# Will this change to a Trainium2 kernel pass its check?

The kernel runs 3 model parts in a row (sana, mpt1b, qwenmoe) on the 8 cores of one Trainium2 chip. It is written with Tile and Bass and kept as a source tree under src/, which a build step joins into one file. The check builds it, runs it in the instruction-level simulator with the race detector on, and compares the outputs with a reference. The source before the change passes.

## The change

~~~diff
--- a/src/common/ln_cols.py
+++ b/src/common/ln_cols.py
@@ -74,8 +74,8 @@
     nc.vector.tensor_scalar(square, mv[:, i, 1:2], EPS[0], None, ALU.add).then_inc(v, 1)
     nc.gpsimd.wait_ge(v, 2 * (s.tiles + i) + 2)
     inverse_root_on_pool(k, b[s.tag + "r"][:, i : i + 1], square).then_inc(k.sem("mid_p"), 1)
-def scale_weight(k, s, chunks, gain):
+def scale_weight(k, engine, chunks, gain):
     for j, w in enumerate(chunks):
         g = k.buf["cols"][:, gain + j : gain + j + 1]
-        k.nc.gpsimd.tensor_scalar(w, w, g, None, ALU.mult).then_inc(k.sem("mid_g"), 1)
+        engine.tensor_scalar(w, w, g, None, ALU.mult).then_inc(k.sem("mid_g"), 1)
 
--- a/src/mpt1b/ln_mid.py
+++ b/src/mpt1b/ln_mid.py
@@ -18,8 +18,7 @@
     b = k.buf
     ln_cols.turn(k, NORM, i, b["m.zs"], b["m.h2O"][:, i, :])
     gather_rows(k, b["m.h2T"][:, i].rearrange("p (r g) f -> p r (g f)", g=2), b["m.h2O"][:, i, :], arrival(k, "mh2", i))
-def scale_weight(k):
-    for j in range(4):
-        k.nc.gpsimd.wait_ge(filled(k, f"m.up{j}"), 16)
-        ln_cols.scale_weight(k, NORM, [k.buf[f"m.up{j}"][:, c, :] for c in range(4)], G_M + 4 * j)
+def scale_weight(k, j):
+    k.nc.vector.wait_ge(filled(k, f"m.up{j}"), 16)
+    ln_cols.scale_weight(k, k.nc.vector, [k.buf[f"m.up{j}"][:, c, :] for c in range(4)], G_M + 4 * j)
 
--- a/src/sana/up.py
+++ b/src/sana/up.py
@@ -7,12 +7,12 @@
 from src.common.stream import filled
 from src.sana.config import B_M, B_UP, BIAS, BLOCKS, BROW_PARTS, CHUNKS, COLS, F_UP, G_M, UP
 from src.sana.dense import product
-from src.sana.ln_mid import NORM
 from src.sana.plan import COL_PARTS, COL_RESTS
 def clear(k):
     k.nc.vector.memset(k.buf["hidR"][:], 0.0)
 def prepare(k):
     nc, b, w = k.nc, k.buf, k.buf["sana.wup"]
+    nc.vector.wait_ge(k.free[SIDE], BIAS)
     nc.vector.tensor_copy(b["bcol"][:], b["cols"][:, B_M : B_M + CHUNKS]).then_inc(k.sem("bcol"), 1)
     nc.tensor.wait_ge(k.sem("bcol"), 1)
     nc.tensor.wait_ge(filled(k, "sana.wup"), 16 * COL_PARTS)
@@ -25,7 +25,7 @@
     nc.scalar.wait_ge(k.full[SIDE], BIAS + 1)
     nc.scalar.copy(b["bvec"][:], k.bank[SIDE][:, 0:COLS]).then_inc(k.free[SIDE], 1)
     nc.gpsimd.wait_ge(k.full[SIDE], BIAS + 1)
-    ln_cols.scale_weight(k, NORM, [w[:, c, :] for c in range(CHUNKS)], G_M)
+    ln_cols.scale_weight(k, nc.gpsimd, [w[:, c, :] for c in range(CHUNKS)], G_M)
 def step(k, t):
     nc, b, n = k.nc, k.buf, UP + t
     if t == 0:
--- a/src/schedule.py
+++ b/src/schedule.py
@@ -103,8 +103,7 @@
         else:
             alibi.load(k, t - 2)
         project.values(k, t)
-        if t == 0:
-            consts.turn_vectors(k, 1)
+    consts.turn_vectors(k, 1)
     up.prepare(k)
     k.nc.gpsimd.wait_ge(k.sem("door"), 16)
     project.query(k, 0)
@@ -171,7 +170,6 @@
     for i in range(1, 4):
         down.step(k, i)
 def mpt_attention(k):
-    m_ln_mid.scale_weight(k)
     m_ln_in.measure(k, 0)
     m_ln_in.normalize(k, 0)
     pe.warm(k, 24, 4)
@@ -184,13 +182,16 @@
         qkv.keys(k, i)
         if i:
             attend.score(k, i - 1)
+            m_ln_mid.scale_weight(k, i - 1)
         if i < 2:
             m_ln_in.turn(k, i + 1)
         qkv.values(k, i)
         qkv.turn(k, i)
         if i:
             attend.mix(k, i - 1)
+    m_ln_mid.scale_weight(k, 2)
     attend.score(k, 2)
+    m_ln_mid.scale_weight(k, 3)
     m_out.step(k, 0)
     q_rows.send_residual(k)
     attend.mix(k, 2)
~~~

## Review

The diff moves consts.turn_vectors(k, 1) after the loop in src/schedule.py, drops a scaling call at the head of mpt_attention and spreads it over four calls. This look asks what stands before and after the loop in the order of the schedule.

~~~text
$ cat -n src/schedule.py | sed -n '70,149p'
70	    stream.issue(k, loads[1:2])
71	    k.nc.gpsimd.wait_ge(k.sem("chunks"), 2)
72	    k.nc.gpsimd.wait_ge(stream.filled(k, "sana.wv"), 16 * plan.HEAD_PARTS)
73	    plan.load_rests(k)
74	    for t in (2, 3):
75	        ln_in.load(k, t, k.nc.sync)
76	    stream.issue(k, loads[2:3])
77	    out.load(k)
78	    out.add_bias(k)
79	    stream.issue(k, loads[3:])
80	def sana_attention(k):
81	    acts.use(k, acts.LOG_EXP)
82	    state.clear(k)
83	    ln_mid.clear(k)
84	    up.clear(k)
85	    ln_in.measure(k, 0)
86	    consts.cast_tables(k)
87	    ln_in.normalize(k, 0)
88	    consts.turn_vectors(k, 0)
89	    ln_in.turn(k, 0)
90	    ln_in.measure(k, 1)
91	    consts.load_vectors(k, 1)
92	    dense.load_rows(k)
93	    pe.warm(k, 20, 1)
94	    for t in range(4):
95	        project.keys(k, t)
96	        if t < 3:
97	            ln_in.normalize(k, t + 1)
98	            ln_in.turn(k, t + 1)
99	        if t == 2:
100	            ln_mid.share_means(k)
101	        if t < 2:
102	            ln_in.measure(k, t + 2)
103	        else:
104	            alibi.load(k, t - 2)
105	        project.values(k, t)
106	        if t == 0:
107	            consts.turn_vectors(k, 1)
108	    up.prepare(k)
109	    k.nc.gpsimd.wait_ge(k.sem("door"), 16)
110	    project.query(k, 0)
111	    state.gather(k)
112	    project.query(k, 1)
113	    project.turn_query(k, 0)
114	    mix.attend(k, 0)
115	    project.query(k, 2)
116	    mix.turn(k, 0)
117	    project.turn_query(k, 1)
118	    mix.attend(k, 1)
119	    project.query(k, 3)
120	    mix.turn(k, 1)
121	    project.turn_query(k, 2)
122	    mix.attend(k, 2)
123	    project.turn_query(k, 3)
124	    mix.turn(k, 2)
125	    mix.attend(k, 3)
126	    mix.turn(k, 3)
127	    ln_mid.put_means(k)
128	    alibi.make(k)
129	def sana_mlp(k):
130	    acts.use(k, acts.GELU)
131	    keys.turn(k, 0)
132	    pe.warm(k, 10, 4)
133	    out.step(k, 0)
134	    m_ln_mid.share_means(k)
135	    out.step(k, 1)
136	    ln_mid.turn(k, 0)
137	    out.share(k, 0)
138	    out.step(k, 2)
139	    ln_mid.turn(k, 1)
140	    out.share(k, 1)
141	    out.step(k, 3)
142	    ln_mid.turn(k, 2)
143	    out.share(k, 2)
144	    keys.turn(k, 1)
145	    ln_mid.turn(k, 3)
146	    out.share(k, 3)
147	    ln_mid.root(k, 0)
148	    up.step(k, 0)
149	    m_ln_mid.put_means(k)
~~~

In src/schedule.py turn_vectors(k, 1) ran at line 107 between values 0 and keys 1; the change puts it directly before up.prepare at line 108. From the name turn_vectors in the diff: which bank, copy and semaphores does it use in src/common/consts.py?

~~~text
$ cat -n src/common/consts.py | sed -n '1,80p'
1	import numpy as np
2	from src.common.arena import SIDE
3	from src.common.kit import BF, F32, P
4	from src.common.pe import flip
5	VECTORS = (
6	    (("sana_g_a", 0, 2240), ("sana_b_a", 18, 2240)),
7	    (("sana_g_m", 36, 0), ("sana_b_m", 54, 0), ("mpt1b_g_a", 72, 2048), ("mpt1b_g_m", 88, 2048), ("qwenmoe_g_a", 104, 2048)),
8	)
9	FIRST, ROWS, PARTS = (0, 36), (36, 84), (4, 11)
10	BUFFERS = {
11	    "ident": ("keep", 0, (P, P), BF),
12	    "ones": ("keep", 256, (P, P), BF),
13	    "cols": ("keep", 512, (P, 120), F32),
14	    "eps": ("keep", 992, (P, 4), F32),
15	    "vecs0": ("work", 30208, (ROWS[0], P), BF),
16	    "vecs1": ("work", 29952, (ROWS[1], P), BF),
17	    "smask": ("keep", 1120, (P, 132), BF),
18	    "delta": ("keep", 17504, (P, 16, 16), BF),
19	    "pick": ("keep", 18016, (P, 16), BF),
20	    "tables": ("work", 27808, (P, 532), F32),
21	}
22	EPS = (1e-5, 1e-6, -0.5)
23	def tables(k):
24	    heads, one = np.arange(P) // 32, np.eye(16)
25	    same = np.concatenate([heads[:, None] == heads[None, :], heads[:, None] == np.arange(4)[None, :]], axis=1)
26	    columns = [np.eye(P), same, np.tile(one.reshape(1, -1), (P, 1)), np.tile(one, (8, 1))]
27	    k.table["tables"] = k.nc.inline_tensor(np.concatenate(columns, axis=1).astype(np.float32), name="tables")
28	def fill(k):
29	    nc, b = k.nc, k.buf
30	    for part in range(2):
31	        last = nc.vector.memset(b[f"vecs{part}"][:], 0.0)
32	    last.then_inc(k.sem("const"), 1)
33	    nc.vector.memset(b["ones"][:], 1.0)
34	    for i, e in enumerate(EPS):
35	        last = nc.vector.memset(b["eps"][:, i : i + 1], e)
36	    last.then_inc(k.sem("const"), 1)
37	def load_vectors(k, part):
38	    nc, rows = k.nc, k.buf[f"vecs{part}"]
39	    nc.scalar.wait_ge(k.sem("const"), 1)
40	    for name, column, length in VECTORS[part]:
41	        row, whole, source = column - FIRST[part], length // P, k.ins[name]
42	        parts = [(rows[row : row + whole, :], source[0 : whole * P].rearrange("(k p) -> k p", p=P))]
43	        if not length:
44	            per = source.rearrange("(r f) -> r f", r=8)
45	            parts = [(rows[row + g : row + 16 : 2, :], per[:, P * g : P * (g + 1)]) for g in range(2)]
46	            for h, w in ((0, 16), (1, 8)):
47	                out = rows[row + 16 + h : row + 17 + h, :].rearrange("o (r p) -> o r p", r=8)[:, :, 0:w]
48	                parts.append((out, per[:, 256 + 16 * h : 256 + 16 * h + w].unsqueeze(0)))
49	        if length % P:
50	            parts.append((rows[row + whole : row + whole + 1, 0 : length % P], source[whole * P : length].unsqueeze(0)))
51	        for out, in_ in parts:
52	            nc.scalar.dma_start(out=out, in_=in_).then_inc(k.sem(f"vecs{part}"), 16)
53	def load_tables(k):
54	    k.nc.scalar.dma_start(out=k.buf["tables"][:], in_=k.table["tables"][:, :]).then_inc(k.sem("tables"), 16)
55	def cast_tables(k):
56	    nc, b = k.nc, k.buf
57	    nc.vector.wait_ge(k.sem("tables"), 16)
58	    at = 0
59	    for name, width in (("ident", P), ("smask", 132), ("delta", 256), ("pick", 16)):
60	        out = b[name][:].rearrange("p a c -> p (a c)") if name == "delta" else b[name][:]
61	        nc.vector.tensor_copy(out, b["tables"][:, at : at + width]).then_inc(k.sem("cast"), 1)
62	        at += width
63	def turn_vectors(k, part):
64	    nc, b = k.nc, k.buf
65	    nc.tensor.wait_ge(k.sem("cast"), 1)
66	    nc.tensor.wait_ge(k.sem(f"vecs{part}"), 16 * PARTS[part])
67	    bank, n = k.bank[SIDE][:].bitcast(BF), ROWS[part]
68	    if part:
69	        nc.tensor.wait_ge(k.free[SIDE], part)
70	    flip(nc, bank, [b[f"vecs{part}"][:, :]], b["ident"]).then_inc(k.full[SIDE], 1)
71	    nc.vector.wait_ge(k.full[SIDE], part + 1)
72	    out = b["cols"][:, FIRST[part] : FIRST[part] + n]
73	    nc.vector.tensor_copy(out, bank[:, 0:n]).then_inc(k.free[SIDE], 1)
~~~

Both sides of the move need the code of up.prepare, named in the diff. This look asks on which bank, at which counts and with which waits the bias product of src/sana/up.py works, and who reads cols there.

~~~text
$ cat -n src/sana/up.py | sed -n '1,60p'
1	from src.common import ln_cols
2	from src.common.arena import SIDE
3	from src.common.exchange import arrival
4	from src.common.kit import ACT, ALU, P
5	from src.common.outbox import post, turn_out
6	from src.common.pe import chain
7	from src.common.stream import filled
8	from src.sana.config import B_M, B_UP, BIAS, BLOCKS, BROW_PARTS, CHUNKS, COLS, F_UP, G_M, UP
9	from src.sana.dense import product
10	from src.sana.ln_mid import NORM
11	from src.sana.plan import COL_PARTS, COL_RESTS
12	def clear(k):
13	    k.nc.vector.memset(k.buf["hidR"][:], 0.0)
14	def prepare(k):
15	    nc, b, w = k.nc, k.buf, k.buf["sana.wup"]
16	    nc.vector.tensor_copy(b["bcol"][:], b["cols"][:, B_M : B_M + CHUNKS]).then_inc(k.sem("bcol"), 1)
17	    nc.tensor.wait_ge(k.sem("bcol"), 1)
18	    nc.tensor.wait_ge(filled(k, "sana.wup"), 16 * COL_PARTS)
19	    nc.tensor.wait_ge(k.sem("rest.sana.wup"), 16 * COL_RESTS)
20	    nc.tensor.wait_ge(k.sem("brow"), 16 * BROW_PARTS)
21	    nc.tensor.wait_ge(k.free[SIDE], BIAS)
22	    pairs = [(b["bcol"][:, c : c + 1].to_broadcast([P, P]), w[:, c, :]) for c in range(CHUNKS)]
23	    pairs.append((b["ones"][0:1, :], b["brow"][0:1, B_UP : B_UP + COLS]))
24	    chain(nc, k.bank[SIDE][:, 0:COLS], pairs).then_inc(k.full[SIDE], 1)
25	    nc.scalar.wait_ge(k.full[SIDE], BIAS + 1)
26	    nc.scalar.copy(b["bvec"][:], k.bank[SIDE][:, 0:COLS]).then_inc(k.free[SIDE], 1)
27	    nc.gpsimd.wait_ge(k.full[SIDE], BIAS + 1)
28	    ln_cols.scale_weight(k, NORM, [w[:, c, :] for c in range(CHUNKS)], G_M)
29	def step(k, t):
30	    nc, b, n = k.nc, k.buf, UP + t
31	    if t == 0:
32	        nc.tensor.wait_ge(k.sem("mid_g"), CHUNKS)
33	    nc.tensor.wait_ge(arrival(k, "h2", t), 32)
34	    acc = product(k, n, t, "h2T", "sana.wup", COL_PARTS)
35	    ut = b["ut"][:, t % 2, :]
36	    nc.vector.wait_ge(k.sem("mid_p"), t + 1)
37	    if t >= 2:
38	        nc.vector.wait_ge(k.sem("up_h"), t - 1)
39	    nc.vector.wait_ge(k.full[n % 4], n // 4 + 1)
40	    nc.vector.scalar_tensor_tensor(ut, acc, b["midr"][:, t : t + 1], b["bvec"][:], ALU.mult, ALU.add).then_inc(k.free[n % 4], 1)
41	    if t >= 2:
42	        m = F_UP[t - 2]
43	        nc.scalar.wait_ge(k.full[4 + m % 3], m // 3 + 1)
44	    nc.scalar.wait_ge(k.free[n % 4], n // 4 + 1)
45	    nc.scalar.activation(b["hs"][:, t % 2, 0:COLS], ut, ACT.Gelu_apprx_tanh).then_inc(k.sem("up_h"), 1)
46	def turn(k, t):
47	    nc, b = k.nc, k.buf
48	    m = F_UP[t]
49	    nc.tensor.wait_ge(k.sem("up_h"), t + 1)
50	    bank = turn_out(k, m, b["hs"][:, t % 2, :], BLOCKS)
51	    nc.vector.wait_ge(k.full[4 + m % 3], m // 3 + 1)
52	    nc.vector.tensor_copy(b["hidO"][:, t, :], bank[:, 0:256])
53	    nc.vector.tensor_copy(b["hidR"][0:24, t, :], bank[0:24, 256:384]).then_inc(k.free[4 + m % 3], 1)
54	    nc.gpsimd.wait_ge(k.free[4 + m % 3], m // 3 + 1)
55	    post(k, b["hidT"], b["hidO"], b["hidR"], "hid", t)
56	def wait_input(k, engine):
57	    for t in range(4):
58	        engine.wait_ge(arrival(k, "h2", t), 32)
~~~

In src/common/consts.py lines 67-73 flip vecs1 into k.bank[SIDE], wait for a free count equal to part, and copy to cols on vector; src/sana/up.py 16-21 reads cols and waits for BIAS. Which lines of src use SIDE or BIAS, and what is the value of BIAS?

~~~text
$ grep -rnE '\bSIDE\b|\bBIAS\b|bank\[7\]|free\[7\]|full\[7\]' src
src/mpt1b/down.py:1:from src.common.arena import SIDE
src/mpt1b/down.py:34:    total = k.bank[SIDE][:, 0:COLS]
src/mpt1b/down.py:36:    nc.tensor.wait_ge(k.free[SIDE], REDUCE + i)
src/mpt1b/down.py:37:    chain(nc, total, [(b["ident"][:, :], b["m.got"][:, i % 2, r, :]) for r in range(8)]).then_inc(k.full[SIDE], 1)
src/mpt1b/down.py:38:    nc.vector.wait_ge(k.full[SIDE], REDUCE + i + 1)
src/mpt1b/down.py:39:    nc.vector.tensor_tensor(b["m.ys"][:, i, :], total, b["m.x1"][:, i, :], op=ALU.add).then_inc(k.free[SIDE], 1)
src/mpt1b/down.py:40:    nc.gpsimd.wait_ge(k.free[SIDE], REDUCE + i + 1)
src/mpt1b/attend.py:1:from src.common.arena import SIDE
src/mpt1b/attend.py:9:    nc.tensor.wait_ge(k.free[SIDE], TURN + i + 1)
src/mpt1b/qkv.py:2:from src.common.arena import SIDE
src/mpt1b/qkv.py:16:        nc.scalar.wait_ge(k.full[SIDE], TURN + i - 1)
src/mpt1b/qkv.py:34:    nc.tensor.wait_ge(k.free[SIDE], TURN + i)
src/mpt1b/qkv.py:35:    bank = k.bank[SIDE][:].bitcast(BF)
src/mpt1b/qkv.py:36:    flip(nc, bank, [b["m.qk"][:, i % 2, P * g : P * (g + 1)] for g in range(4)], b["ident"]).then_inc(k.full[SIDE], 1)
src/mpt1b/qkv.py:37:    nc.vector.wait_ge(k.full[SIDE], TURN + i + 1)
src/mpt1b/qkv.py:39:    nc.vector.tensor_copy(out, bank[:, 0:512].rearrange("p (g f) -> p g f", g=4)).then_inc(k.free[SIDE], 1)
src/qwenmoe/project.py:1:from src.common.arena import SIDE
src/qwenmoe/project.py:16:    k.nc.sync.wait_ge(k.free[SIDE], REDUCE + 1)
src/sana/mix.py:1:from src.common.arena import SIDE
src/sana/mix.py:9:        nc.tensor.wait_ge(k.free[SIDE], STATE + 1)
src/sana/config.py:12:BIAS, STATE, SIDE_END = 2, 3, 4
src/sana/state.py:1:from src.common.arena import SIDE
src/sana/state.py:7:    nc, b, bank = k.nc, k.buf, k.bank[SIDE]
src/sana/state.py:10:    nc.tensor.wait_ge(k.free[SIDE], STATE)
src/sana/state.py:17:    last.then_inc(k.full[SIDE], 1)
src/sana/state.py:19:    nc.vector.wait_ge(k.full[SIDE], STATE + 1)
src/sana/state.py:24:    last.then_inc(k.free[SIDE], 1)
src/sana/ln_in.py:2:from src.common.arena import SIDE
src/sana/ln_in.py:19:            engine.wait_ge(k.free[SIDE], 1)
src/sana/up.py:2:from src.common.arena import SIDE
src/sana/up.py:8:from src.sana.config import B_M, B_UP, BIAS, BLOCKS, BROW_PARTS, CHUNKS, COLS, F_UP, G_M, UP
src/sana/up.py:21:    nc.tensor.wait_ge(k.free[SIDE], BIAS)
src/sana/up.py:24:    chain(nc, k.bank[SIDE][:, 0:COLS], pairs).then_inc(k.full[SIDE], 1)
src/sana/up.py:25:    nc.scalar.wait_ge(k.full[SIDE], BIAS + 1)
src/sana/up.py:26:    nc.scalar.copy(b["bvec"][:], k.bank[SIDE][:, 0:COLS]).then_inc(k.free[SIDE], 1)
src/sana/up.py:27:    nc.gpsimd.wait_ge(k.full[SIDE], BIAS + 1)
src/common/arena.py:5:ACC, FLIP, SIDE = (0, 1, 2, 3), (4, 5, 6), 7
src/common/consts.py:2:from src.common.arena import SIDE
src/common/consts.py:67:    bank, n = k.bank[SIDE][:].bitcast(BF), ROWS[part]
src/common/consts.py:69:        nc.tensor.wait_ge(k.free[SIDE], part)
(46 lines in all)
~~~

Lines 15-16 of src/common/consts.py place vecs0 at 30208 and vecs1 at 29952 of work, and the move lengthens the life of vecs1. Which tiles in src have a declared place in work, and do any overlap the bytes from 29952?

~~~text
$ grep -rnE '\("work", ' src
src/mpt1b/plan.py:28:    "mmidws": ("work", 34720, (P, CHUNKS), F32),
src/mpt1b/plan.py:29:    "mmidwm": ("work", 34784, (P, CHUNKS), F32),
src/mpt1b/plan.py:30:    "mmidwb": ("work", 34848, (P, CHUNKS), F32),
src/mpt1b/plan.py:31:    "mmidwg": ("work", 34912, (P, 8, CHUNKS), F32),
src/mpt1b/plan.py:32:    "mmidmean": ("work", 35456, (P, TILES), F32),
src/mpt1b/plan.py:36:    "m.qkT": ("work", 0, (P, 4, TILES * P), BF),
src/mpt1b/plan.py:37:    "m.v": ("work", 3072, (P, TILES, COLS), BF),
src/mpt1b/plan.py:38:    "m.s": ("work", 4608, (P, 2, 384), F32),
src/mpt1b/plan.py:39:    "m.p": ("work", 7680, (P, 2, 384), BF),
src/mpt1b/plan.py:40:    "m.pT": ("work", 9216, (P, 2, 384), BF),
src/mpt1b/plan.py:41:    "m.mixO": ("work", 10976, (P, TILES, COLS), BF),
src/mpt1b/plan.py:42:    "m.zs": ("work", 14048, (P, 2, COLS), BF),
src/mpt1b/plan.py:43:    "m.h2O": ("work", 15200, (P, TILES, COLS), BF),
src/mpt1b/plan.py:44:    "m.z": ("work", 24736, (P, 2, DIM), BF),
src/mpt1b/plan.py:45:    "m.gap": ("work", 24736, (P, 2, 384), F32),
src/mpt1b/plan.py:46:    "m.qk": ("work", 32928, (P, 2, 512), BF),
src/mpt1b/plan.py:53:    "m.ys": ("work", 12512, (P, TILES, COLS), BF),
src/mpt1b/plan.py:54:    "m.hid": ("work", 32928, (P, 2, 512), BF),
src/mpt1b/plan.py:55:    "m.hidT": ("work", 16736, (P, TILES, 8, P), BF),
src/mpt1b/plan.py:71:    places = (narrow(6), narrow(7), ("work", 24736), narrow(0))
src/qwenmoe/plan.py:17:    "q.rows": ("work", 8192, (TOKENS, 2048), BF),
src/qwenmoe/plan.py:23:    "q.s": ("work", 10240, (TOKENS, 4, 2, 64), F32),
src/qwenmoe/plan.py:24:    "q.rot": ("work", 8192, (TOKENS, 4, 2, 64), F32),
src/qwenmoe/plan.py:26:    "q.qm": ("work", 22880, (P, 2, TOKENS, TOKENS), BF),
src/qwenmoe/plan.py:42:    "q.pm": ("work", 0, (P, 4, TOKENS, TOKENS), BF),
src/qwenmoe/plan.py:43:    "q.mx": ("work", 2048, (TOKENS, COLS), BF),
src/qwenmoe/plan.py:44:    "q.mixO": ("work", 2560, (P, 32), BF),
src/qwenmoe/plan.py:45:    "q.ys": ("work", 3136, (TOKENS, COLS), BF),
src/qwenmoe/plan.py:46:    "q.y2": ("work", 3648, (TOKENS, 8, COLS), BF),
src/qwenmoe/plan.py:60:    places = {"q": (narrow(10), mpt.V[2]), "k": (narrow(11), mpt.OUT[2]), "v": (("work", 0), mpt.ATTEND[2] + 1)}
src/sana/plan.py:32:    "bvec": ("work", 30464, (P, COLS), F32),
src/sana/plan.py:33:    "ut": ("work", 31584, (P, 2, COLS), F32),
src/sana/plan.py:34:    "midwg": ("work", 33824, (P, 8, 19), F32),
src/sana/plan.py:35:    "midws": ("work", 34432, (P, 19), F32),
src/sana/plan.py:36:    "midwm": ("work", 34528, (P, 19), F32),
src/sana/plan.py:37:    "midwb": ("work", 34624, (P, 19), F32),
src/sana/plan.py:38:    "bcol": ("work", 35488, (P, CHUNKS), BF),
src/sana/plan.py:39:    "kt": ("work", 0, (P, TILES, HEAD_COLS), BF),
src/sana/plan.py:40:    "vt": ("work", 2304, (P, TILES, HEAD_COLS), BF),
src/sana/plan.py:41:    "qs": ("work", 4608, (P, 2, HEAD_COLS), BF),
(57 lines in all)
~~~

The scaling moves to the vector engine in src/mpt1b/ln_mid.py and keeps the semaphore mid_g; one wait on it stands at line 32 of src/sana/up.py. Which lines of src wait on mid_g, touch m.up tiles, or read the cols tile?

~~~text
$ grep -rnE 'mid_g|m\.up|"cols"|scale_weight|"bcol"|turn_vectors' src
src/mpt1b/ln_mid.py:21:def scale_weight(k):
src/mpt1b/ln_mid.py:23:        k.nc.gpsimd.wait_ge(filled(k, f"m.up{j}"), 16)
src/mpt1b/ln_mid.py:24:        ln_cols.scale_weight(k, NORM, [k.buf[f"m.up{j}"][:, c, :] for c in range(4)], G_M + 4 * j)
src/mpt1b/plan.py:69:    up = [(f"m.up{j}", narrow(2 + j), (4, MID), _chunks(w[512 * j : 512 * (j + 1), :]), free[j]) for j in range(4)]
src/mpt1b/up.py:11:        nc.tensor.wait_ge(k.sem("mid_g"), NORM.gains + CHUNKS)
src/mpt1b/up.py:13:    pairs = [(b["m.h2T"][:, i, c, :], b[f"m.up{c // 4}"][:, c % 4, 512 * g : 512 * (g + 1)]) for c in range(CHUNKS)]
src/qwenmoe/rows.py:47:    gain = b["cols"][:, G_A : G_A + CHUNKS].unsqueeze(2).to_broadcast([P, CHUNKS, TOKENS])
src/sana/plan.py:38:    "bcol": ("work", 35488, (P, CHUNKS), BF),
src/sana/up.py:16:    nc.vector.tensor_copy(b["bcol"][:], b["cols"][:, B_M : B_M + CHUNKS]).then_inc(k.sem("bcol"), 1)
src/sana/up.py:17:    nc.tensor.wait_ge(k.sem("bcol"), 1)
src/sana/up.py:22:    pairs = [(b["bcol"][:, c : c + 1].to_broadcast([P, P]), w[:, c, :]) for c in range(CHUNKS)]
src/sana/up.py:28:    ln_cols.scale_weight(k, NORM, [w[:, c, :] for c in range(CHUNKS)], G_M)
src/sana/up.py:32:        nc.tensor.wait_ge(k.sem("mid_g"), CHUNKS)
src/schedule.py:88:    consts.turn_vectors(k, 0)
src/schedule.py:107:            consts.turn_vectors(k, 1)
src/schedule.py:174:    m_ln_mid.scale_weight(k)
src/common/ln_rows.py:46:            gain = b["cols"][0:w, s.gain + c : s.gain + c + 1]
src/common/ln_rows.py:47:            bias = None if s.bias is None else b["cols"][0:w, s.bias + c : s.bias + c + 1]
src/common/consts.py:13:    "cols": ("keep", 512, (P, 120), F32),
src/common/consts.py:63:def turn_vectors(k, part):
src/common/consts.py:72:    out = b["cols"][:, FIRST[part] : FIRST[part] + n]
src/common/ln_cols.py:77:def scale_weight(k, s, chunks, gain):
src/common/ln_cols.py:79:        g = k.buf["cols"][:, gain + j : gain + j + 1]
src/common/ln_cols.py:80:        k.nc.gpsimd.tensor_scalar(w, w, g, None, ALU.mult).then_inc(k.sem("mid_g"), 1)
~~~

The SIDE grep gives BIAS 2 and STATE 3; the turn frees SIDE twice, which BIAS in src/sana/up.py meets. Among printed places bvec at 30464 lies past vecs1, but the work list was cut. Which tiles of src/sana/plan.py lie near 29952?

~~~text
$ cat -n src/sana/plan.py | sed -n '1,80p'
1	import concourse.bass as bass
2	from src.common.kit import BF, F32, P
3	from src.common.stream import wide
4	from src.sana.config import BROW, CHUNKS, COLS, DIM, HEAD_COLS, ONES, REPEATED, TILES
5	CORE = ("core_a", "core_b", "hbm")
6	SHARDS = {
7	    "sana_w_o": (None, CORE), "sana_b_o": (CORE,),
8	    "sana_w_mup": (None, CORE), "sana_b_mup": (CORE,), "sana_w_mdown": (None, CORE), "sana_b_mdown": (CORE,),
9	}
10	BUFFERS = {
11	    "x": ("c", 0, (P, TILES, DIM), BF),
12	    "h": ("a", 0, (P, TILES, CHUNKS, P), BF),
13	    "mixT": ("b", 0, (P, TILES, CHUNKS, P), BF),
14	    "h2T": ("a", 0, (P, TILES, CHUNKS, P), BF),
15	    "hidT": ("b", 0, (P, TILES, CHUNKS, P), BF),
16	    **{f"y0_{t}": ("c", 4480 * t, (P, 8, COLS), BF) for t in range(TILES)},
17	    "brow": ("keep", 1408, (1, BROW), BF),
18	    "bo": ("keep", 2560, (P, COLS), BF),
19	    "xres": ("keep", 4832, (P, TILES, COLS), BF),
20	    "x1": ("keep", 7072, (P, TILES, COLS), F32),
21	    "lnst": ("keep", 11552, (P, TILES, 5, 6), F32),
22	    "lnmv": ("keep", 12032, (P, TILES, 2), F32),
23	    "lntmp": ("keep", 12064, (P, TILES), F32),
24	    "lnr": ("keep", 12096, (P, TILES), F32),
25	    "midst": ("keep", 12128, (P, TILES, 1, 6), F32),
26	    "midgot": ("keep", 12224, (P, TILES, 8, 6), F32),
27	    "midmv": ("keep", 12992, (P, TILES, 2), F32),
28	    "midtmp": ("keep", 13024, (P, TILES), F32),
29	    "midr": ("keep", 13056, (P, TILES), F32),
30	    "midmean": ("keep", 1024, (P, TILES), F32),
31	    "mid0": ("keep", 1056, (P, TILES), F32),
32	    "bvec": ("work", 30464, (P, COLS), F32),
33	    "ut": ("work", 31584, (P, 2, COLS), F32),
34	    "midwg": ("work", 33824, (P, 8, 19), F32),
35	    "midws": ("work", 34432, (P, 19), F32),
36	    "midwm": ("work", 34528, (P, 19), F32),
37	    "midwb": ("work", 34624, (P, 19), F32),
38	    "bcol": ("work", 35488, (P, CHUNKS), BF),
39	    "kt": ("work", 0, (P, TILES, HEAD_COLS), BF),
40	    "vt": ("work", 2304, (P, TILES, HEAD_COLS), BF),
41	    "qs": ("work", 4608, (P, 2, HEAD_COLS), BF),
42	    "qT": ("work", 5760, (P, 3, TILES * P), BF),
43	    "saug": ("work", 8832, (P, 3, 132), BF),
44	    "den": ("work", 9632, (P, 2, 3, 4), F32),
45	    "rec": ("work", 9728, (P, 2, 3, 4), F32),
46	    "ms": ("work", 9824, (P, 2, HEAD_COLS), BF),
47	    "mixO": ("work", 10976, (P, TILES, 256), BF),
48	    "mixR": ("work", 13024, (32, TILES, P), BF),
49	    "zs": ("work", 14048, (P, 2, HEAD_COLS), BF),
50	    "h2O": ("work", 15200, (P, TILES, 256), BF),
51	    "h2R": ("work", 17248, (32, TILES, P), BF),
52	    "hs": ("work", 18272, (P, 2, HEAD_COLS), BF),
53	    "hidO": ("work", 19424, (P, TILES, 256), BF),
54	    "hidR": ("work", 21472, (32, TILES, P), BF),
55	    "ys": ("work", 22496, (P, TILES, COLS), BF),
56	}
57	def first_column(engine, core):
58	    first = core * HEAD_COLS - ((core + 1) >> 3) * REPEATED
59	    return engine.snap(first.with_bounds(min_val=0, max_val=DIM - HEAD_COLS))
60	def _heads(k, source, bias):
61	    def parts(slot):
62	        cols = bass.ds(k.head0, HEAD_COLS)
63	        rows = source[0:2176, cols].rearrange("(k p) c -> p k c", p=P)
64	        last = [(slot[0:ONES, 17, :], source[2176:DIM, cols]), (slot[ONES : ONES + 1, 17, :], bias[cols].unsqueeze(0))]
65	        return [(slot[:, 0:17, :], rows), *last]
66	    return parts
67	def clear_chunks(k):
68	    v, b = k.nc.vector, k.buf
69	    for name in ("sana.wk", "sana.wv", "sana.wq"):
70	        v.memset(b[name][ONES:P, 17, :], 0.0)
71	    v.memset(b["sana.wo"][0:REPEATED, 14, :], 0.0)
72	    for name in ("sana.wup", "sana.wdown"):
73	        v.memset(b[name][96:P, 17, :], 0.0)
74	    v.memset(b["h"][ONES:P, :, 17, :], 0.0).then_inc(k.sem("chunks"), 1)
75	    v.wait_ge(k.sem("chunks"), 1)
76	    v.memset(b["h"][ONES : ONES + 1, :, 17, :], 1.0).then_inc(k.sem("chunks"), 1)
77	def _by_core(source, rows):
78	    n = DIM // rows
79	    per = source[0 : rows * n].rearrange("(r f) c -> r f c", f=rows)
80	    def parts(slot):
~~~

The cut list leaves open which other tiles have work offsets from 24000 up, and line 104 of src/schedule.py has alibi.load inside the loop, now ahead of the turn. Which tiles are placed at 24000 to 32999, and where does alibi load?

~~~text
$ grep -rnE '\b(2[4-9]|3[0-2])[0-9]{3}\b|alibi\.|"alibi|vecs[01]|"gap|"dist' src
src/mpt1b/alibi.py:6:    k.table["gap"] = k.nc.inline_tensor(both, name="gap")
src/mpt1b/alibi.py:9:        k.nc.scalar.dma_start(out=k.buf["m.gap"][:], in_=k.table["gap"][:, :, :]).then_inc(k.sem("gap"), 16)
src/mpt1b/alibi.py:12:        k.nc.scalar.dma_start(out=k.buf["m.slope"][:], in_=slope).then_inc(k.sem("gap"), 16)
src/mpt1b/alibi.py:15:    nc.vector.wait_ge(k.sem("gap"), 32)
src/mpt1b/alibi.py:16:    nc.vector.tensor_scalar(b["m.neg"][:], b["m.slope"][:], -1.0, None, ALU.mult).then_inc(k.sem("alibi"), 1)
src/mpt1b/alibi.py:17:    nc.vector.wait_ge(k.sem("alibi"), 1)
src/mpt1b/alibi.py:20:        nc.vector.scalar_tensor_tensor(b["m.alibi"][:, h, :], gap, b["m.neg"][:, h : h + 1], mask, ALU.mult, ALU.add).then_inc(k.sem("alibi"), 1)
src/mpt1b/plan.py:44:    "m.z": ("work", 24736, (P, 2, DIM), BF),
src/mpt1b/plan.py:45:    "m.gap": ("work", 24736, (P, 2, 384), F32),
src/mpt1b/plan.py:46:    "m.qk": ("work", 32928, (P, 2, 512), BF),
src/mpt1b/plan.py:54:    "m.hid": ("work", 32928, (P, 2, 512), BF),
src/mpt1b/plan.py:71:    places = (narrow(6), narrow(7), ("work", 24736), narrow(0))
src/mpt1b/attend.py:16:        nc.vector.wait_ge(k.sem("alibi"), 3)
src/sana/plan.py:32:    "bvec": ("work", 30464, (P, COLS), F32),
src/sana/plan.py:33:    "ut": ("work", 31584, (P, 2, COLS), F32),
src/schedule.py:30:        alibi.table(k)
src/schedule.py:104:            alibi.load(k, t - 2)
src/schedule.py:128:    alibi.make(k)
src/common/consts.py:15:    "vecs0": ("work", 30208, (ROWS[0], P), BF),
src/common/consts.py:16:    "vecs1": ("work", 29952, (ROWS[1], P), BF),
src/common/consts.py:20:    "tables": ("work", 27808, (P, 532), F32),
~~~

m.gap ends at 24736 plus 2 times 384 times 4 = 27808, and bvec begins at 30464, so neither overlaps vecs1. m.z, also at 24736 but with (2, DIM) in BF, reaches across it; it is a tile of the mpt1b part. Line 69 of src/mpt1b/plan.py places m.up0 to m.up3 with free[j]. What must be done before each is loaded, and could the new vector waits stand ahead of it?

~~~text
$ cat -n src/mpt1b/plan.py | sed -n '26,90p'
26	    "mmidtmp": ("keep", 17312, (P, TILES), F32),
27	    "mmidr": ("keep", 17344, (P, TILES), F32),
28	    "mmidws": ("work", 34720, (P, CHUNKS), F32),
29	    "mmidwm": ("work", 34784, (P, CHUNKS), F32),
30	    "mmidwb": ("work", 34848, (P, CHUNKS), F32),
31	    "mmidwg": ("work", 34912, (P, 8, CHUNKS), F32),
32	    "mmidmean": ("work", 35456, (P, TILES), F32),
33	    "m.max": ("keep", 17376, (P, 6), F32),
34	    "m.sum": ("keep", 17408, (P, 6), F32),
35	    "m.inv": ("keep", 17440, (P, 6), F32),
36	    "m.qkT": ("work", 0, (P, 4, TILES * P), BF),
37	    "m.v": ("work", 3072, (P, TILES, COLS), BF),
38	    "m.s": ("work", 4608, (P, 2, 384), F32),
39	    "m.p": ("work", 7680, (P, 2, 384), BF),
40	    "m.pT": ("work", 9216, (P, 2, 384), BF),
41	    "m.mixO": ("work", 10976, (P, TILES, COLS), BF),
42	    "m.zs": ("work", 14048, (P, 2, COLS), BF),
43	    "m.h2O": ("work", 15200, (P, TILES, COLS), BF),
44	    "m.z": ("work", 24736, (P, 2, DIM), BF),
45	    "m.gap": ("work", 24736, (P, 2, 384), F32),
46	    "m.qk": ("work", 32928, (P, 2, 512), BF),
47	}
48	MLP_BUFFERS = {
49	    "m.part": ("b", 0, (P, TILES, DIM), BF),
50	    "m.got": ("ring", NARROW, (P, 2, 8, COLS), BF),
51	    "m.y1_0": ("a", 0, (P, 8, COLS), BF),
52	    "m.y1_1": ("a", 4096, (P, 8, COLS), BF),
53	    "m.ys": ("work", 12512, (P, TILES, COLS), BF),
54	    "m.hid": ("work", 32928, (P, 2, 512), BF),
55	    "m.hidT": ("work", 16736, (P, TILES, 8, P), BF),
56	    "m.y1_2": ("a", 8192, (P, 8, COLS), BF),
57	}
58	def _chunks(source):
59	    return lambda slot: [(slot[:, :, 0 : source.shape[1]], source.rearrange("(c p) n -> p c n", p=P))]
60	def _pieces(source, n):
61	    width = DIM // n
62	    rows = source.rearrange("(c p) n -> p c n", p=P)
63	    return lambda slot: [(slot[:, :, width * j : width * (j + 1)], rows[:, :, width * j : width * (j + 1)]) for j in range(n)]
64	def loads(k):
65	    i, square, more, w = k.ins, (CHUNKS, COLS), (CHUNKS, COLS + 2), k.ins["mpt1b_w_up"]
66	    places = {"v": (10, None), "q": (0, sana.KV + 6), "k": (1, sana.KV + 7), "o": (11, None)}
67	    first = [(f"m.w{n}", narrow(j), more if n == "o" else square, _chunks(i[f"mpt1b_w_{n}"][:, :]), after) for n, (j, after) in places.items()]
68	    free = (sana.QUERY + 3, sana.OUT + 3, sana.OUT + 3, sana.UP + 3)
69	    up = [(f"m.up{j}", narrow(2 + j), (4, MID), _chunks(w[512 * j : 512 * (j + 1), :]), free[j]) for j in range(4)]
70	    w = i["mpt1b_w_down"]
71	    places = (narrow(6), narrow(7), ("work", 24736), narrow(0))
72	    free = (sana.DOWN + 3, sana.DOWN + 3, V[1], QK[2])
73	    down = [(f"m.down{j}", places[j], (2, DIM), _pieces(w[COLS * j : COLS * (j + 1), :], DOWN_PARTS[j]), free[j]) for j in range(4)]
74	    return first, up, down
~~~

The new waits stand on vector inside mpt_attention. What is called in src/schedule.py before, between and after the scaling?

~~~text
$ cat -n src/schedule.py | sed -n '147,226p'
147	    ln_mid.root(k, 0)
148	    up.step(k, 0)
149	    m_ln_mid.put_means(k)
150	    keys.turn(k, 2)
151	    ln_mid.root(k, 1)
152	    up.step(k, 1)
153	    up.turn(k, 0)
154	    ln_mid.root(k, 2)
155	    keys.turn(k, 3)
156	    up.step(k, 2)
157	    up.turn(k, 1)
158	    ln_mid.root(k, 3)
159	    keys.turn(k, 4)
160	    up.turn(k, 2)
161	    pe.warm(k, 8, 4)
162	    up.step(k, 3)
163	    keys.turn(k, 5)
164	    up.turn(k, 3)
165	    acts.use(k, acts.LOG_EXP)
166	    pe.warm(k, 8, 4)
167	    down.step(k, 0)
168	    keys.turn(k, 6)
169	    pe.warm(k, 10, 4)
170	    keys.turn(k, 7)
171	    for i in range(1, 4):
172	        down.step(k, i)
173	def mpt_attention(k):
174	    m_ln_mid.scale_weight(k)
175	    m_ln_in.measure(k, 0)
176	    m_ln_in.normalize(k, 0)
177	    pe.warm(k, 24, 4)
178	    m_ln_in.turn(k, 0)
179	    pe.warm(k, 20, 4)
180	    for i in range(3):
181	        if i < 2:
182	            m_ln_in.measure(k, i + 1)
183	            m_ln_in.normalize(k, i + 1)
184	        qkv.keys(k, i)
185	        if i:
186	            attend.score(k, i - 1)
187	        if i < 2:
188	            m_ln_in.turn(k, i + 1)
189	        qkv.values(k, i)
190	        qkv.turn(k, i)
191	        if i:
192	            attend.mix(k, i - 1)
193	    attend.score(k, 2)
194	    m_out.step(k, 0)
195	    q_rows.send_residual(k)
196	    attend.mix(k, 2)
197	    m_ln_mid.turn(k, 0)
198	    m_ln_mid.share(k, 0)
199	    m_out.step(k, 1)
200	    m_ln_mid.turn(k, 1)
201	    m_ln_mid.share(k, 1)
202	def mpt_mlp(k):
203	    acts.use(k, acts.GELU)
204	    m_ln_mid.root(k, 0)
205	    pe.warm(k, 8, 7)
206	    m_up.step(k, 0, 0)
207	    m_out.step(k, 2)
208	    m_ln_mid.turn(k, 2)
209	    m_ln_mid.share(k, 2)
210	    m_ln_mid.root(k, 1)
211	    m_up.step(k, 0, 1)
212	    m_up.turn(k, 0, 0)
213	    m_up.turn(k, 0, 1)
214	    m_ln_mid.root(k, 2)
215	    for c in range(4):
216	        m_down.step(k, 0, c)
217	    m_down.wait_parts(k, 0)
218	    q_rows.send_parts(k)
219	    q_project.load(k)
220	    m_up.step(k, 1, 0)
221	    m_up.step(k, 1, 1)
222	    m_up.turn(k, 1, 0)
223	    q_rows.add_up(k)
224	    q_rows.wait_parts(k, k.nc.gpsimd)
225	    m_down.scatter(k, 0)
226	    q_rows.measure(k)
~~~

The printed m.up loads follow steps of the sana part; all 18 plus 16 increments of mid_g must meet one wait, NORM.gains plus CHUNKS. What are CHUNKS, V and QK for mpt1b, and which lines of src name gains?

~~~text
$ grep -rnE 'gains|^NORM|^CHUNKS|CHUNKS, |^V\b|^QK|^V,|G_M|B_M\b|stream\.issue|= .*\.loads\(|def (issue|filled|narrow|wide|load_mpt|warm)|wait_ge\(k\.used|FIRST_FLIP|TURN,' src
src/mpt1b/ln_mid.py:4:from src.mpt1b.config import COLS, DIM, F_MID, G_M
src/mpt1b/ln_mid.py:7:NORM = ln_cols.ColumnNorm("mmid", TILES0, 2, 5, CHUNKS0, COLS, DIM, F_MID, (128, 128))
src/mpt1b/ln_mid.py:24:        ln_cols.scale_weight(k, NORM, [k.buf[f"m.up{j}"][:, c, :] for c in range(4)], G_M + 4 * j)
src/mpt1b/config.py:3:CHUNKS = 16
src/mpt1b/config.py:8:QK, V, SCORE, ATTEND, OUT = (28, 30, 36), (29, 33, 39), (31, 37, 42), (34, 40, 45), (44, 47, 49)
src/mpt1b/config.py:13:TURN, REDUCE, SIDE_END = 4, 7, 10
src/mpt1b/config.py:14:G_A, G_M = 72, 88
src/mpt1b/plan.py:3:from src.mpt1b.config import CHUNKS, COLS, DIM, DOWN_PARTS, MID, QK, TILES, V
src/mpt1b/plan.py:11:    "m.h": ("a", 0, (P, TILES, CHUNKS, P), BF),
src/mpt1b/plan.py:12:    "m.mixT": ("b", 4608, (P, TILES, CHUNKS, P), BF),
src/mpt1b/plan.py:13:    "m.h2T": ("a", 0, (P, TILES, CHUNKS, P), BF),
src/mpt1b/plan.py:65:    i, square, more, w = k.ins, (CHUNKS, COLS), (CHUNKS, COLS + 2), k.ins["mpt1b_w_up"]
src/mpt1b/ln_in.py:8:NORM = ln_rows.RowNorm("mln", TILES0, 512, 0, LN_IN, (FIRST, OTHER, OTHER), DIM, G_A, None)
src/mpt1b/up.py:4:from src.mpt1b.config import CHUNKS, F_UP, UP
src/mpt1b/up.py:11:        nc.tensor.wait_ge(k.sem("mid_g"), NORM.gains + CHUNKS)
src/mpt1b/qkv.py:6:from src.mpt1b.config import CHUNKS, COLS, QK, TURN, V
src/mpt1b/out.py:5:from src.mpt1b.config import CHUNKS, COLS, OUT, TILES
src/qwenmoe/config.py:3:CHUNKS = 16
src/qwenmoe/project.py:6:from src.qwenmoe.config import ANGLE_PARTS, BIAS_PARTS, CHUNKS, COLS, QK, RMS, ROWS, TOKENS, V
src/qwenmoe/rows.py:5:from src.qwenmoe.config import CHUNKS, DIM, EPS, G_A, RMS, ROWS, SUM, TOKENS
src/qwenmoe/rows.py:47:    gain = b["cols"][:, G_A : G_A + CHUNKS].unsqueeze(2).to_broadcast([P, CHUNKS, TOKENS])
src/qwenmoe/plan.py:4:from src.qwenmoe.config import CHUNKS, COLS, EXTRA, PAST, QK, ROWS, TOKENS
src/qwenmoe/plan.py:19:    "q.h": ("ring", TAIL + 4608, (P, CHUNKS, TOKENS), BF),
src/qwenmoe/plan.py:58:    i, square = k.ins, (CHUNKS, COLS)
src/qwenmoe/out.py:5:from src.qwenmoe.config import CHUNKS, COLS, OUT, TOKENS
src/sana/ln_mid.py:7:NORM = ln_cols.ColumnNorm("mid", 0, 0, 0, 0, COLS, DIM, F_MID, BLOCKS)
src/sana/config.py:3:CHUNKS = 18
src/sana/config.py:13:G_A, B_A, G_M, B_M = 0, 18, 36, 54
src/sana/project.py:6:from src.sana.config import CHUNKS, F_QUERY, GROUPS, HEAD_COLS, KV, QUERY
src/sana/plan.py:4:from src.sana.config import BROW, CHUNKS, COLS, DIM, HEAD_COLS, ONES, REPEATED, TILES
src/sana/plan.py:12:    "h": ("a", 0, (P, TILES, CHUNKS, P), BF),
src/sana/plan.py:13:    "mixT": ("b", 0, (P, TILES, CHUNKS, P), BF),
src/sana/plan.py:14:    "h2T": ("a", 0, (P, TILES, CHUNKS, P), BF),
src/sana/plan.py:15:    "hidT": ("b", 0, (P, TILES, CHUNKS, P), BF),
src/sana/plan.py:103:    heads, cols, more = (CHUNKS, HEAD_COLS), (CHUNKS, COLS), (CHUNKS, COLS + 2)
src/sana/ln_in.py:7:NORM = ln_rows.RowNorm("ln", 0, 448, 0, LN_IN, (FIRST, OTHER, OTHER, OTHER), DIM, G_A, B_A)
src/sana/dense.py:4:from src.sana.config import BROW_PARTS, CHUNKS, COLS
src/sana/up.py:8:from src.sana.config import B_M, B_UP, BIAS, BLOCKS, BROW_PARTS, CHUNKS, COLS, F_UP, G_M, UP
src/sana/up.py:16:    nc.vector.tensor_copy(b["bcol"][:], b["cols"][:, B_M : B_M + CHUNKS]).then_inc(k.sem("bcol"), 1)
src/sana/up.py:28:    ln_cols.scale_weight(k, NORM, [w[:, c, :] for c in range(CHUNKS)], G_M)
(56 lines in all)
~~~

The printed SIDE list was cut at 40 of 46 lines, so its remaining users in src/common are open. Which lines of src/common/stream.py name SIDE, the bank list, the regions of the arena or the waits of a stream load?

~~~text
$ grep -rnE 'SIDE|\.bank\[|"work"|"keep"|RING|NARROW|narrow|after|free|def ' src/common/stream.py
3:WIDE, NARROW = 10_368, 8_192
4:TAIL = 12 * NARROW + 64
5:def wide(j):
7:def narrow(j):
8:    return ("ring", NARROW * j)
9:def place_loads(k, loads):
12:def filled(k, name):
14:def issue(k, loads):
16:    for name, _, _, parts, after in loads:
17:        if after is not None:
18:            sp.wait_ge(k.full[after % 4], after // 4 + 1)
~~~

The last lines give CHUNKS 18 and 16, a fifth ColumnNorm argument of CHUNKS0 for mpt1b, and a wait on k.full in stream.issue before each load whose after is not None. They did not show which field of ColumnNorm is gains, the order of issue, or the users of SIDE cut from the list. Does the changed kernel pass?

## Verdict

1. The change turns vecs1 after the loop, and moves the m.up scaling from gpsimd to vector between attention steps.
2. Order of cols: consts.py:73 increments k.free[SIDE]; the new vector wait in up.prepare is for BIAS = 2, which turns 0 and 1 reach. The copy to bcol follows the write. The gpsimd read of gains waits for the bias product (up.py:27), itself behind bcol. The order of cols is closed.
3. Bank SIDE: state.py:10 waits for STATE = 3, so the turns and the bias product keep counts 0, 1, 2. Six lines of that list were cut; a user inside the loop is unlikely, but open.
4. Memory: vecs1 holds 29952 to 30208. m.gap, loaded inside the loop, ends at 24736 + 3072 = 27808; bvec starts at 30464. m.z and m.down2, at 24736, reach across vecs1 but belong to the mpt1b part, whose attention comes after this use; the rest of the cut list is likely clear.
5. mid_g weighs most, since two engines now increment it. sana/up.py:32 waits for 18, from gpsimd. Vector waits for step 0's product (up.py:39) before mpt_attention, so its increments follow that wait. mpt1b/up.py:11 waits for gains + 16, likely 34, the whole total. Closed if gains is 18.
6. Blocking: plan.py:68 gates m.up on sana QUERY, OUT and UP products, before mpt_attention; m.down2 and m.down3 wait for V[1] and QK[2]. If the up loads are issued first, as is likely, vector cannot block. Issue order is open, weighed as likely harmless.

Forecast: passes.

## The check

~~~text
tile_stack_sana_mpt1b_qwenmoe.py: 42 modules, 1752 lines
Relative error of output 0 in the simulator: 2.815e-03
Relative error of output 1 in the simulator: 4.233e-03
Relative error of output 2 in the simulator: 5.200e-03
1 passed
~~~

## What the pass rests on

The check passed, outputs within 5.2e-03. That did not settle the issue order of the loads. The new vector wait in src/sana/up.py stands between a write of cols and a read of it on the same engine. Do the docs say whether one engine's own program order orders such accesses?

~~~text
$ grep -rnE '[Ss]ame engine|same-engine|program order|RaceCondition|pipelin' docs
(library or docs, not printed)
~~~

Yes: docs/trainium-docs/engines/02-vector-engine.md, line 325, reports stale reads on trn2, in the default relaxed ordering mode, in two patterns where a vector instruction read what the one just before it had written and no semaphore stood between them: a one-column tensor_reduce result taken as a per-partition scalar operand, and the last columns of a freshly written tile (about 32 in bf16) read by tensor_copy. A semaphore, another vector instruction in between, or the strict ordering setting each removed them. Does the run race on cols once the new wait in src/sana/up.py is taken away?

The vector wait for k.free[SIDE] at BIAS, 2, guards cols. src/common/consts.py:73 writes columns 36 to 119 on vector and increments that semaphore; the next vector instruction, in up.prepare, copies the B_M columns 54 to 71 to bcol. Before the move, this write stood at step 0 of the loop, with later vector work between. Now the copy follows it directly. Without the wait nothing shows that the write has landed, so the race detector should report a data race on cols, with vector on both sides.

~~~diff
--- a/src/sana/up.py
+++ b/src/sana/up.py
@@ -12,7 +12,6 @@
     k.nc.vector.memset(k.buf["hidR"][:], 0.0)
 def prepare(k):
     nc, b, w = k.nc, k.buf, k.buf["sana.wup"]
-    nc.vector.wait_ge(k.free[SIDE], BIAS)
     nc.vector.tensor_copy(b["bcol"][:], b["cols"][:, B_M : B_M + CHUNKS]).then_inc(k.sem("bcol"), 1)
     nc.tensor.wait_ge(k.sem("bcol"), 1)
     nc.tensor.wait_ge(filled(k, "sana.wup"), 16 * COL_PARTS)
~~~

The build should succeed, and the simulator should stop with RaceCondition on the cols tile: the bcol tensor_copy of src/sana/up.py reads what the tensor_copy at src/common/consts.py:73 wrote, both on vector.

~~~text
tile_stack_sana_mpt1b_qwenmoe.py: 42 modules, 1751 lines
E   concourse.bass_interp.WorkerRaceCondition: Worker process crashed during simulation: 1 (exit code 1), 2 (exit code 1), 3 (exit code 1), 4 (exit code 1), 5 (exit code 1), 6 (exit code 1), 7 (exit code 1), 8 (exit code 1)
E   Worker 1 raised bass_rust.RaceCondition: Single-core race (core 0)
E   READ(timed_kernel/cols_96) without proper synchronization with prior op WRITE(timed_kernel/cols_96) which is DVE instruction #89, but this READ is only synchronized with DVE instructions through #86.
E   Prior Instruction I-817 : DVE TensorCopy wait:S[full7]>=2 out=[dt.float32@timed_kernel/cols_96_set+36:[[120, 128], [1, 84]]] in=[dt.bfloat16@bank7_set:[[1024, 128], [1, 84]]]  update:S[free7]++1 layer=timed_kernel
E   Current Instruction I-818 : DVE TensorCopy out=[dt.bfloat16@timed_kernel/bcol_134_set:[[18, 128], [1, 18]]] in=[dt.float32@timed_kernel/cols_96_set+54:[[120, 128], [1, 18]]]  update:S[bcol]++1 layer=timed_kernel
E   Prior WRITE AP: PhysicalAccessPattern(ap=[[120, 128], [1, 84]], offset=36, dtype=dt.float32, dynamic_ap_info=None, memref='timed_kernel/cols_96', memsetref='timed_kernel/cols_96_set', shape_register=None, bass_ap=None)
E   Current READ AP: PhysicalAccessPattern(ap=[[120, 128], [1, 18]], offset=54, dtype=dt.float32, dynamic_ap_info=None, memref='timed_kernel/cols_96', memsetref='timed_kernel/cols_96_set', shape_register=None, bass_ap=None)
E   Shadow view of prior WRITE:441
E   Shadow view of current READ:442
E   Prior Instruction Traceback:
E     File "test_sim_stack_sana_mpt1b_qwenmoe.py", line 1161, in test_tile_stack_sana_mpt1b_qwenmoe
E       _rtest()
E     File "test_sim_stack_sana_mpt1b_qwenmoe.py", line 867, in test_tile_stack_sana_mpt1b_qwenmoe
E       _ret = tile_stack_sana_mpt1b_qwenmoe_kernel(tc, ins, outs)
E     File "src/main.py:8, in tile_stack_sana_mpt1b_qwenmoe_kernel
E       schedule__run(tc, ins, outs)
E     File "src/schedule.py:39, in schedule__run
E       schedule__sana_attention(k)
E     File "src/schedule.py:106, in schedule__sana_attention
E       common_consts__turn_vectors(k, 1)
E     File "src/common/consts.py:73, in common_consts__turn_vectors
E       nc.vector.tensor_copy(out, bank[:, 0:n]).then_inc(k.free[common_arena__SIDE], 1)
E   Current Instruction Traceback:
E     File "test_sim_stack_sana_mpt1b_qwenmoe.py", line 1161, in test_tile_stack_sana_mpt1b_qwenmoe
E       _rtest()
E     File "test_sim_stack_sana_mpt1b_qwenmoe.py", line 867, in test_tile_stack_sana_mpt1b_qwenmoe
E       _ret = tile_stack_sana_mpt1b_qwenmoe_kernel(tc, ins, outs)
E     File "src/main.py:8, in tile_stack_sana_mpt1b_qwenmoe_kernel
E       schedule__run(tc, ins, outs)
E     File "src/schedule.py:39, in schedule__run
E       schedule__sana_attention(k)
E     File "src/schedule.py:107, in schedule__sana_attention
E       sana_up__prepare(k)
E     File "src/sana/up.py:15, in sana_up__prepare
E       nc.vector.tensor_copy(b["bcol"][:], b["cols"][:, sana_config__B_M : sana_config__B_M + sana_config__CHUNKS]).then_inc(k.sem("bcol"), 1)
E   caused by RuntimeError: in instruction I-818: OpDebugInfo(OpDebugInfoData { op_name: None, tensorizer_id: None, filename: Some("tile_stack_sana_mpt1b_qwenmoe.py"), lineno: Some(1430), bass_funcname: Some("sana_up__prepare"), kernel_name: Some("test_tile_stack_sana_mpt1b_qwenmoe:timed_kernel"), 
E   (The other workers' errors are in this exception's `raised`, and on stderr.)
1 failed
~~~

## Why

In the changed kernel, the copy to bcol in src/sana/up.py is the next vector instruction after the write of cols columns 36 to 119 at src/common/consts.py:73. That write increments k.free[SIDE], and the copy stands behind the new vector wait for BIAS, 2. This kernel passed; with that wait alone removed, the run ended in RaceCondition: the read of cols was synchronized with DVE instructions through #86, while the write was #89. No run isolates the moved m.up scaling, the shared semaphore mid_g or the longer life of vecs1. To carry away: the copy to bcol passed with the calls of three further loop steps between it and the write of cols, passed directly after the write with a wait on k.free[SIDE], and failed there without that wait.

Read before the verdict: src/schedule.py:70-149, src/common/consts.py:1-80, src/sana/up.py:1-60, src/sana/plan.py:1-80, src/mpt1b/plan.py:26-90, src/schedule.py:147-226.
